# Will this change to a Trainium2 kernel pass its check?

The kernel runs 3 model parts in a row (t5enc, olmod, granited) on the 8 cores of one Trainium2 chip. It is written with Tile and Bass and kept as a source tree under src/, which a build step joins into one file. The check builds it, runs it in the instruction-level simulator with the race detector on, and compares the outputs with a reference. The source before the change passes.

## The change

~~~diff
--- a/src/granited/config.py
+++ b/src/granited/config.py
@@ -11,7 +11,7 @@
 LANES = {0: 6}
 PIECE = 1024
 O_BEHIND = (4, 0, 0)
-HOLDS = {8: 3, 13: 4, 33: 5, 38: 6, 48: 7, 54: 8, 71: 9, 76: 10, 88: 11, 94: 12, 112: 13}
+HOLDS = {}
 SPEC = {
     "g_m": (None, EVERY),
     "w_q": (None, None, EVERY),
--- a/src/granited/plan.py
+++ b/src/granited/plan.py
@@ -17,12 +17,12 @@
     L.pk, L.ps = L.arena.banks("granited keys"), L.arena.banks("granited")
 def slots(L, a, b, c, d, e, f):
     ring = lambda *places: Ring(L.arena.tile, places)
-    L.k_ring, L.kv_ring = ring(*b.slots(SLOT, 2)), ring(b.take(SLOT))
-    q1, last, q0 = a.take(2 * SLOT), a.take(SLOT), a.take(2 * SLOT)
-    late = e.slots(SLOT, 6)
+    L.k_ring, L.kv_ring = ring(*c.slots(SLOT, 2)), ring(c.take(SLOT))
+    q0, q1, last = c.take(2 * SLOT), a.take(2 * SLOT), a.take(SLOT)
+    late = [*e.slots(SLOT, 6), *a.slots(SLOT, 2)]
     kt0, v0 = e.take(KT), e.take(2 * SLOT)
-    gate_up = [b.take(SLOT), a.take(SLOT), e.take(SLOT), *d.slots(SLOT, 8), a.take(SLOT)]
-    L.gu_ring, L.d_ring = ring(*gate_up, *late[:3]), ring(*c.slots(SLOT, 5), *late[3:])
+    gate_up = [*b.slots(SLOT, 4), a.take(SLOT), e.take(SLOT), *d.slots(SLOT, 8), a.take(SLOT)]
+    L.gu_ring, L.d_ring = ring(*gate_up), ring(*late)
     L.q_ring, L.v_ring = ring(q0, q1), ring(v0, d.take(2 * SLOT))
     L.o_ring = ring(f.hi - 2 * SLOT)
     return last, kt0
--- a/src/granited/steps.py
+++ b/src/granited/steps.py
@@ -7,8 +7,8 @@
 from src.granited import attn, consts, loads, mlp, plan, qkv, residual
 from src.granited.config import B, OWN
 from src.olmod.rows import bf16_rows
-def block(L, others):
-    return Block([*L.landings, *others], len(L.landings) + 1)
+def block(L):
+    return Block(L.landings, len(L.landings))
 def take_x(L, rows):
     L.rows = rows
     own_columns(L.kit, L.x_own[:], rows, OWN)
@@ -50,6 +50,7 @@
         "open_x": lambda: residual.open_x(L, L.before.x1t),
         "first_x": lambda: residual.first_x(L, bf16_rows(L.before.d_all), L.before.diag),
         "load_early": lambda: loads.until(L, 0, "q"),
+        "load_gate_up": lambda n: loads.until(L, 0, f"gu{n}"),
         "load": lambda l: loads.until(L, l, "d3"),
         "tables": lambda: preload(L.nc, LN_EXP),
         "keys": keys,
--- a/src/olmod/config.py
+++ b/src/olmod/config.py
@@ -22,9 +22,9 @@
 NT = 4
 NR = NG // NT
 NEG = -(2.0**100)
-WARM_A, WARM_B, WARM_Z, WARM_X = 0, 4, 0, 2
+WARM_A, WARM_B, WARM_Z, WARM_X = 0, 4, 9, 2
 EARLY, SHORT, LANES, PIECE = 3, 512, 5, KIB
-LAST_UP_HOLD, DOWN_HOLDS = 1, (1, 2, 2, 2, 2, 2)
+LAST_UP_HOLD, DOWN_HOLDS = 2, (0, 0, 3, 0, 0, 0)
 SPEC = {
     "w_q": (None, EVERY),
     "w_k": (None, EVERY),
--- a/src/schedule.py
+++ b/src/schedule.py
@@ -22,28 +22,28 @@
     F01 X2 F02 F03 X3 F04 O4 O5 X4 X5
 """
 FEED_FORWARD = """
-    olmod.allocate olmod.load_keys:8 olmod.load_qkv olmod.load_keys:12 olmod.load_values:1 olmod.rows
-    L1 G:0,2 C2 G:2,4 C3 G:4,5 J0 D0 part:0 C4 L2 L3 G:5,7 C5 L4 L5 J1 G:7,9 olmod.masks
+    sent load_down olmod.allocate olmod.load_qkv olmod.load_keys:12 olmod.load_values:1 olmod.rows
+    L1 G:0,2 C:2,3 G:2,4 C:4,5 G:4,5 J0 D0 L2 L3 part:0 G:5,7 L4 L5 J1 G:7,9 olmod.masks
     olmod.keys:0 J2 G:9,11 Z0 olmod.keys:1 J3 J4 G:11,13 olmod.load_values:5 I0 olmod.x W0 J5
     olmod.keys:2 G:13,15 olmod.turn_x olmod.rotation G:15,16 olmod.queries G:16,17 olmod.squares olmod.gain
     olmod.new_values olmod.load_output olmod.load_gate_up:2 olmod.no_tokens olmod.place_values
-    olmod.keys:3 G:17,19 olmod.rotate olmod.keys:4 G:19,21 olmod.load_values:9 olmod.keys:5
-    G:21,23 olmod.keys:6,7 G:23,25 olmod.load_values:12 olmod.load_gate_up:6 olmod.keys:8,9
-    olmod.tables olmod.norm_qk olmod.keys:10 olmod.place_qk olmod.keys:11 olmod.scores olmod.late
+    olmod.keys:3 G:17,19 olmod.rotate olmod.keys:4 G:19,21 olmod.load_values:9 olmod.keys:5 G:21,23
+    olmod.keys:6 G:23,25 olmod.load_values:12 olmod.load_gate_up:6 D1 part:1 olmod.keys:7,8 D2 part:2
+    olmod.tables olmod.norm_qk olmod.keys:9 Z1 D3 olmod.place_qk olmod.keys:10 Z2 olmod.keys:11 olmod.scores olmod.late
 """
 OLMOD = """
-    load_gate_up:15 softmax t5enc.D:1,0,3 weights t5enc.D:1,3,4 t5enc.part:1 values load_gate_up:16 load_down
-    mix t5enc.Z1 t5enc.D2 granited.allocate granited.vectors output t5enc.part:2 t5enc.D3 granited.constants
-    granited.own_gains granited.rope residual t5enc.part:3 residual_rows t5enc.Z2 hidden granited.load_early
-    down t5enc.D4 t5enc.Z3 settle sum granited.load:0 t5enc.part:4 granited.open_x t5enc.D5
-    granited.keys:0,0,1,2,3 norm t5enc.part:5
+    load_gate_up:15 t5enc.part:3 softmax weights values load_gate_up:16 load_down
+    mix t5enc.Z3 t5enc.D4 granited.allocate granited.vectors output t5enc.part:4 t5enc.D5 granited.load_early
+    granited.constants granited.own_gains granited.rope residual t5enc.part:5 residual_rows t5enc.Z4 hidden
+    granited.load_gate_up:3 down t5enc.Z5 granited.load_gate_up:7 settle sum t5enc.rows granited.load:0 granited.open_x
+    granited.keys:0,0,1,2,3 granited.idle:4 norm granited.first_x result:0 granited.project:0 result:1 granited.x
 """
 GRANITED = """
-    first_x olmod.result:0 project:0 olmod.result:1 x attend:0 t5enc.Z4 idle:9 out:0 t5enc.Z5 idle:16
-    load:1 mlp:0 t5enc.rows tables idle:10 down:0 next:1 keys:1,0,1,2,3 idle:4 project:1 attend:1 idle:16
-    out:1 idle:16
+    attend:0 idle:16 out:0 idle:16
+    load:1 mlp:0 tables idle:10 down:0 next:1 keys:1,0,1,2,3 idle:4 project:1 attend:1 idle:16
+    t5enc.W1 t5enc.W2 out:1 idle:16
     load:2 mlp:1 tables idle:10 down:1 next:2 keys:2,0,1,2,3 idle:4 project:2 attend:2
-    t5enc.W1 t5enc.W2 t5enc.W3 t5enc.W4 t5enc.W5 idle:9 out:2 idle:9 mlp:2 idle:9 down:2
+    t5enc.W3 t5enc.W4 t5enc.W5 idle:9 out:2 idle:9 mlp:2 idle:9 down:2
 """
 def program(kit, t5, ol, gr):
     ex, arena = kit.ex, kit.arena
@@ -66,9 +66,9 @@
         run("t5enc", FIRST_HIDDEN)
         t5.ring, t5.down_ring, t5.sums_ring = (arena.banks(f"t5enc {n}") for n in ("ffn", "down", "sums"))
         run("t5enc", FEED_FORWARD)
-    with ex.block(olmod.block(ol, plan.late_landings(t5), 5)):
+    with ex.block(olmod.block(ol, plan.late_landings(t5), 4)):
         run("olmod", OLMOD)
-    with ex.block(granited.block(gr, [t5.pair])):
+    with ex.block(granited.block(gr)):
         run("granited", GRANITED)
         see_all(kit.tc, kit.nc.sync, kit.stream.log, ex.log)
         run("granited", "finish")
--- a/src/t5enc/config.py
+++ b/src/t5enc/config.py
@@ -13,7 +13,7 @@
 N_SN, N_PB, N_PT = 2, 4, 8
 N_XY = 3
 N_HID = 5
-ALL_DVE = (1,)
+EARLY_SUMS = 3
 N_LAND = 2
 SLICES = ((0, 2), (2, 4), (4, 5))
 ORDER = [(1, j) for j in range(NF)] + [(i, j) for j in range(NF) for i in range(2, NT)]
--- a/src/t5enc/down.py
+++ b/src/t5enc/down.py
@@ -3,7 +3,7 @@
 from src.common.exchange import SLICES
 from src.common.layout import span
 from src.common.routes import on_rank0
-from src.t5enc.config import ALL_DVE, D, DC, N_HID, NF
+from src.t5enc.config import D, DC, N_HID, NF
 from src.t5enc.plan import late_slots, out_late, out_slot, out_view, part_out, part_view
 WIDE = 512
 def down(L, i, lo=0, hi=D // WIDE):
@@ -12,8 +12,7 @@
         for j in range(NF):
             hid, w = L.hid[i % N_HID][:, span(j, 1)], L.w_d[:, j, span(q, 1, WIDE)]
             L.nc.tensor.matmul(bank[:], hid, w, start=j == 0, stop=j == NF - 1)
-        copy = L.nc.vector.tensor_copy if i in ALL_DVE else copier(L.nc, q + 1)
-        copy(part_out(L, i)[:, span(q, 1, WIDE)], bank[:])
+        copier(L.nc, q + 1)(part_out(L, i)[:, span(q, 1, WIDE)], bank[:])
 def send(L, i):
     L.ex.scatter(("part", i), part_view(L, i), part_out(L, i), SLICES)
 def residual(L, i):
@@ -31,7 +30,7 @@
     if hi == 8 and i == 0:
         L.ex.send(("out", i), out_view(L), out)
 def arrive_out(L):
-    L.ex.arrive(("out", 0), [out_view(L)])
+    L.ex.arrive(("out", 0), [out_view(L)], hold=True)
 def send_rows(L):
     dst = out_late(L)
     L.ex.to_rank0(("out", 1), lambda r: dst[:, r, :], late_slots(L), acquire=[dst])
--- a/src/t5enc/loads.py
+++ b/src/t5enc/loads.py
@@ -27,12 +27,13 @@
         L.w_o, ins["w_o"][:, :].rearrange("(r p j) n -> p r j n", p=P, j=2),
         L.w_o[:].rearrange("p (r j) n -> p r j n", j=2),
     )
-    down = by_tile(ins["w_down"])
     s.run("t5_ffn", [
         w_o,
         *(hidden(L, n, m, name) for n in range(len(SLICES)) for m, name in enumerate(("w_gate", "w_up"))),
-        *(Load(L.w_d, down[:, lo:hi, :], L.w_d[:, lo:hi, :]) for lo, hi in ((0, 3), (3, NF))),
     ])
+def down(L):
+    w = by_tile(L.ins["w_down"])
+    L.stream.run("t5_down", [Load(L.w_d, w[:, j, :], L.w_d[:, j, :], hold=1, lanes=3, piece=1024) for j in range(NF)])
 def hidden(L, n, m, name):
     lo, hi = SLICES[n]
     return Load(L.w_gu[n], by_tile(L.ins[name])[:, :, span(lo, hi - lo)], L.w_gu[n][:, m])
--- a/src/t5enc/plan.py
+++ b/src/t5enc/plan.py
@@ -2,11 +2,11 @@
 from src.common.base import BF16, F32, KIB, N_CORES, P
 from src.common.exchange import Block
 from src.t5enc.config import (
-    DC, DH, HEADS, KT_D, N_HID, N_LAND, N_PB, N_PT, N_SN, N_XY, NF, NT, SLICES, SSQ_GROUPS, STRIP, T, D,
+    DC, DH, EARLY_SUMS, HEADS, KT_D, N_HID, N_LAND, N_PB, N_PT, N_SN, N_XY, NF, NT, SLICES, SSQ_GROUPS, STRIP, T, D,
 )
 MIX_O = 0
 PART_O = 0
-OUT_O = 4 * KIB
+OUT_O = 12 * KIB
 SEND_O = 8 * KIB
 XYRAW_O = 16 * KIB
 SUM_O = 19 * KIB
@@ -52,7 +52,7 @@
     L.v = z("v", [NT, HEADS, DH + 1])
     L.flip = z("flip", [P])
     L.g_a, L.g_af, L.g_m = z("g_a", [KT_D]), z("g_af", [KT_D], F32), z("g_m", [2])
-    L.ssx, L.rstd, L.split = z("ssx", [NT], F32), z("rstd", [NT], F32), z("split", [2 * NT])
+    L.ssx, L.rstd, L.split = z("ssx", [NT], F32), z("rstd", [NT], F32), z("split", [NT, 2])
     L.nmax = z("nmax", [2 * 2 * NT], F32)
     L.rinv = z("rinv", [NT, HEADS], F32)
     z.next = z.hi - 32
@@ -62,10 +62,10 @@
     L.gu = [z(f"gu{n}", [2 * P]) for n in range(3)]
     L.gl = [z(f"gl{n}", [P]) for n in range(3)]
     L.rb2 = [z(f"rb2_{n}", [P], F32) for n in range(N_HID)]
-    L.sst = [cut(L.land, SST_O + n * 8 * 32 * 2, [8, 32]) for n in range(2)]
+    L.sst = cut(L.land, SST_O, [2, 8, 32])
     L.sum = cut(L.land, SUM_O, [DC], F32)
     L.ssq = [sums(f"ssq_in{n}", [8 * 32 * len(group)]) for n, group in enumerate(SSQ_GROUPS)]
-    L.ssq2, L.rstd2, L.split2 = sums("ssq2", [8 * NT], F32), sums("rstd2", [NT], F32), sums("split2", [2 * NT])
+    L.ssq2, L.rstd2, L.split2 = sums("ssq2", [NT, 8], F32), sums("rstd2", [NT], F32), sums("split2", [NT, 2])
 def attention_banks(L):
     a = L.arena
     L.pt_bank, (L.o_bank,), L.s = a.fixed("t5enc exps"), a.fixed("t5enc products"), a.fixed("t5enc scores", 1024)
@@ -73,11 +73,11 @@
 def block(L):
     L.mix01 = L.arena.tile("mix01", [P, 2 * 8 * 2 * P], BF16, L.at_k)
     free = [L.land[:, LAND // 2 - 16 :], L.mix01[:]]
-    return Block([*free, *(t[:] for t in (*L.xy, *L.ssq))], 2 * NT + len(SSQ_GROUPS) + 3)
+    return Block([*free, *(t[:] for t in (*L.xy, *L.ssq))], 2 * NT + len(SSQ_GROUPS) + EARLY_SUMS + 2)
 def next_landing(L, n):
     return cut(L.ssq[0], 0, [n], F32)[0:N_CORES]
 def late_landings(L):
-    return [L.land[:, PART_O // 2 : (PART_O + N_LAND * 4 * KIB) // 2]]
+    return [L.land[:, PART_O // 2 : (PART_O + N_LAND * 4 * KIB) // 2], L.pair]
 def mix_view(L, i):
     return cut(L.mix01, 4 * KIB * i, [8, 2 * P]) if i < 2 else cut(L.land, MIX_O + 4 * KIB * (i - 2), [8, 2 * P])
 def xy_view(L, i):
--- a/src/t5enc/qkv.py
+++ b/src/t5enc/qkv.py
@@ -25,7 +25,7 @@
     scale(8 + acts, 16)
 def row_stats(L, i):
     squares(L.nc, L.junk[:], L.x[i][:], accum_out=L.ssx[:, i : i + 1])
-    rstd_of(L, L.ssx[:, i : i + 1], L.rstd[:, i : i + 1], L.split[:, 2 * i : 2 * i + 2])
+    rstd_of(L, L.ssx[:, i : i + 1], L.rstd[:, i : i + 1], L.split[:, i : i + 1, :])
 def project_qk(L, which, i):
     bank = L.ring.bank()
     w, xt = L.w_qkv[which], L.xt[:, :, i * P : (i + 1) * P]
--- a/src/t5enc/stats.py
+++ b/src/t5enc/stats.py
@@ -4,23 +4,24 @@
 from src.t5enc.config import D, N_HID, RMS_EPS
 from src.t5enc.plan import ssq_view
 def rstd_of(L, ssq, rstd, split=None):
-    by_pow(L.nc, rstd, ssq, RMS_EPS, D, L.mhalf[:, 0:1])
+    by_pow(L.nc, rstd, ssq, RMS_EPS, D, L.mhalf[:, 0:1].broadcast_to([P, rstd.shape[1]]))
     if split is not None:
-        two_summands(L.nc.gpsimd, split[:, 0:1], split[:, 1:2], rstd)
+        two_summands(L.nc.gpsimd, split[:, :, 0], split[:, :, 1], rstd)
 def row_broadcast(L, split, out_row):
     bank = L.ring.bank()
     column_to_rows(L.nc, bank[:, 0:P], [split[:, n : n + 1] for n in range(2)], L.const.ident[:])
     L.nc.vector.tensor_copy(out_row, bank[:, 0:P])
 def ffn_columns(L, i):
-    L.nc.vector.transpose(L.sst[i % 2], ssq_view(L, i))
-def ffn_stats(L, i):
-    part, n = L.sst[i % 2].rearrange("p r c -> p c r")[:, 0, :], 8
+    L.nc.vector.transpose(L.sst[:, i % 2], ssq_view(L, i))
+def ffn_stats(L, i, tiles=1):
+    lo, n = i % 2, 8
+    part = L.sst[:, lo : lo + tiles, :, 0]
     while n > 1:
         n //= 2
-        total = L.ssq2[:, 8 * i + n : 8 * i + 2 * n]
-        L.nc.gpsimd.tensor_tensor(total, part[:, 0:n], part[:, n : 2 * n], ALU.add)
+        total = L.ssq2[:, i : i + tiles, n : 2 * n]
+        L.nc.gpsimd.tensor_tensor(total, part[:, :, 0:n], part[:, :, n : 2 * n], ALU.add)
         part = total
-    rstd_of(L, part, L.rstd2[:, i : i + 1], L.split2[:, 2 * i : 2 * i + 2])
+    rstd_of(L, part[:, :, 0], L.rstd2[:, i : i + tiles], L.split2[:, i : i + tiles, :])
 def ffn_row(L, i):
-    row_broadcast(L, L.split2[:, 2 * i : 2 * i + 2], L.rb2[i % N_HID][:])
+    row_broadcast(L, L.split2[:, i, :], L.rb2[i % N_HID][:])
 
--- a/src/t5enc/steps.py
+++ b/src/t5enc/steps.py
@@ -42,7 +42,7 @@
         "B": lambda n: idle(L.nc, L.ring.bank(), L.const.zeros, n),
         "T": lambda i: qkv.transpose_x(L, i),
         "U": lambda i: qkv.row_stats(L, i),
-        "R": lambda i: stats.row_broadcast(L, L.split[:, 2 * i : 2 * i + 2], L.rb[:, span(i, 1)]),
+        "R": lambda i: stats.row_broadcast(L, L.split[:, i, :], L.rb[:, span(i, 1)]),
         "K": project_k,
         "E": lambda i: evacs.pop(0)(),
         "Q": lambda i: qkv.project_qk(L, 0, i)(),
@@ -91,12 +91,15 @@
             columns(1)
         if j == NF - 1:
             later.pop()()
-    def columns(i):
-        stats.ffn_columns(L, i)
-        stats.ffn_stats(L, i)
+    def columns(*tiles):
+        for i in tiles:
+            stats.ffn_columns(L, i)
+        stats.ffn_stats(L, tiles[0], len(tiles))
     return {
         "F": lambda ij: up(*divmod(ij, 10)),
         "C": columns,
+        "load_down": lambda: loads.down(L),
+        "sent": lambda: L.stream.payload_sent(),
         "L": lambda i: stats.ffn_row(L, i),
         "G": lambda n, m: ffn.ffn_unit(L, ORDER[n:m]),
         "D": lambda i, *banks: down.down(L, i, *banks),
~~~

## Review

The diff moves OUT_O from 4 KiB to 12 KiB, turns L.sst into one cut, adds L.pair to late_landings and changes the Block count. Which tiles lie at PART_O, OUT_O, SEND_O, SST_O and SUM_O in L.land, and where does L.pair lie, in src/t5enc/plan.py?

~~~text
$ cat -n src/t5enc/plan.py | sed -n '1,80p'
1	from src.common.arena import cut
2	from src.common.base import BF16, F32, KIB, N_CORES, P
3	from src.common.exchange import Block
4	from src.t5enc.config import (
5	    DC, DH, HEADS, KT_D, N_HID, N_LAND, N_PB, N_PT, N_SN, N_XY, NF, NT, SLICES, SSQ_GROUPS, STRIP, T, D,
6	)
7	MIX_O = 0
8	PART_O = 0
9	OUT_O = 4 * KIB
10	SEND_O = 8 * KIB
11	XYRAW_O = 16 * KIB
12	SUM_O = 19 * KIB
13	ROWS_O = 20 * KIB
14	SST_O = ROWS_O + (NT - 1) * DC * 2
15	LAND = 24 * KIB
16	SN_O = 0
17	PB_O = SN_O + N_SN * T * 4
18	PT_O = PB_O + N_PB * T * 2
19	JUNK_O = PT_O
20	SCRATCH = PT_O + N_PT * T * 2
21	def allocate(L):
22	    a = L.arena
23	    L.pair = L.nc.dram_tensor("t5_pair", [P, (NT - 1) * D], BF16)[:, :]
24	    e, f = a.zone("e"), a.zone("f")
25	    L.land, L.scratch = e("land", [LAND // 2]), f("scratch", [SCRATCH // 2])
26	    L.at_k = e.next
27	    w_k, w_q, w_v = (e(name, [KT_D, DC]) for name in ("w_k", "w_q", "w_v"))
28	    L.w_qkv = [w_q, w_k, w_v]
29	    L.xt, L.xyraw = cut(L.land, 0, [KT_D, T]), cut(L.land, XYRAW_O, [2, T])
30	    L.junk = cut(L.scratch, JUNK_O, [D])
31	    x, xy = a.zone("b"), a.zone("b")
32	    L.x = [x(f"x{i}", [D]) for i in range(NT)]
33	    L.xy = [xy(f"xy{i}", [16 * P]) for i in range(NT)]
34	    weights, down = a.zone("d"), a.zone("c")
35	    L.w_gu = [weights(f"w_gu{lo}", [2, KT_D, (hi - lo) * P]) for lo, hi in SLICES]
36	    L.w_d = down("w_d", [NF, D])
37	    attention(L, a.zone("a"))
38	    strips, ffn = a.zone("g"), a.zone("g")
39	    L.bias = [strips(f"bias{h}", [STRIP]) for h in range(HEADS)]
40	    feed_forward(L, ffn, a.zone("h"))
41	def attention(L, z):
42	    L.w_o = z("w_o", [KT_D, DC])
43	    L.qt, L.kt = z("qt", [2, T]), z("kt", [2, T])
44	    L.rb = z("rb", [T], F32)
45	    L.xs, L.xres = z("xs", [NT, DC]), z("xres", [2, T])
46	    L.mixq = [z(f"mixq{n}", [DC]) for n in range(2)]
47	    L.mixt = [z(f"mixt{n}", [2 * P]) for n in range(2)]
48	    L.xyp = [z(f"xyp{n}", [2 * P]) for n in range(N_XY)]
49	    L.sq = [z(f"sq{n}", [2 * P]) for n in range(N_XY)]
50	    L.ssqcol = [z(f"ssqcol{n}", [32]) for n in range(2)]
51	    L.ssqrow = [z(f"ssqrow{n}", [32 * len(group)]) for n, group in enumerate(SSQ_GROUPS)]
52	    L.v = z("v", [NT, HEADS, DH + 1])
53	    L.flip = z("flip", [P])
54	    L.g_a, L.g_af, L.g_m = z("g_a", [KT_D]), z("g_af", [KT_D], F32), z("g_m", [2])
55	    L.ssx, L.rstd, L.split = z("ssx", [NT], F32), z("rstd", [NT], F32), z("split", [2 * NT])
56	    L.nmax = z("nmax", [2 * 2 * NT], F32)
57	    L.rinv = z("rinv", [NT, HEADS], F32)
58	    z.next = z.hi - 32
59	    L.mhalf = z("mhalf", [1], F32)
60	def feed_forward(L, z, sums):
61	    L.hid = [z(f"hid{n}", [NF * P]) for n in range(N_HID)]
62	    L.gu = [z(f"gu{n}", [2 * P]) for n in range(3)]
63	    L.gl = [z(f"gl{n}", [P]) for n in range(3)]
64	    L.rb2 = [z(f"rb2_{n}", [P], F32) for n in range(N_HID)]
65	    L.sst = [cut(L.land, SST_O + n * 8 * 32 * 2, [8, 32]) for n in range(2)]
66	    L.sum = cut(L.land, SUM_O, [DC], F32)
67	    L.ssq = [sums(f"ssq_in{n}", [8 * 32 * len(group)]) for n, group in enumerate(SSQ_GROUPS)]
68	    L.ssq2, L.rstd2, L.split2 = sums("ssq2", [8 * NT], F32), sums("rstd2", [NT], F32), sums("split2", [2 * NT])
69	def attention_banks(L):
70	    a = L.arena
71	    L.pt_bank, (L.o_bank,), L.s = a.fixed("t5enc exps"), a.fixed("t5enc products"), a.fixed("t5enc scores", 1024)
72	    L.ring = a.banks("t5enc attention")
73	def block(L):
74	    L.mix01 = L.arena.tile("mix01", [P, 2 * 8 * 2 * P], BF16, L.at_k)
75	    free = [L.land[:, LAND // 2 - 16 :], L.mix01[:]]
76	    return Block([*free, *(t[:] for t in (*L.xy, *L.ssq))], 2 * NT + len(SSQ_GROUPS) + 3)
77	def next_landing(L, n):
78	    return cut(L.ssq[0], 0, [n], F32)[0:N_CORES]
79	def late_landings(L):
80	    return [L.land[:, PART_O // 2 : (PART_O + N_LAND * 4 * KIB) // 2]]
~~~

The lines show land of 24 KiB with PART_O 0, OUT_O 4 KiB, SEND_O 8 KiB, XYRAW_O 16 KiB, SUM_O 19 KiB, ROWS_O 20 KiB; L.pair is a DRAM tensor. The hunk of src/t5enc/down.py shows an import of out_late, out_slot and out_view: which bytes do these views use after OUT_O becomes 12 KiB?

~~~text
$ cat -n src/t5enc/plan.py | sed -n '77,125p'
77	def next_landing(L, n):
78	    return cut(L.ssq[0], 0, [n], F32)[0:N_CORES]
79	def late_landings(L):
80	    return [L.land[:, PART_O // 2 : (PART_O + N_LAND * 4 * KIB) // 2]]
81	def mix_view(L, i):
82	    return cut(L.mix01, 4 * KIB * i, [8, 2 * P]) if i < 2 else cut(L.land, MIX_O + 4 * KIB * (i - 2), [8, 2 * P])
83	def xy_view(L, i):
84	    return L.xy[i][:].rearrange("p (r c) -> p r c", r=8)
85	def part_view(L, i):
86	    return cut(L.land, PART_O + 4 * KIB * (i % N_LAND), [8, DC])
87	def part_out(L, i):
88	    return cut(L.land, SEND_O + 4 * KIB * (i % N_LAND), [D])
89	def weights_of(L, half, k, j):
90	    n = j // 2
91	    return L.w_gu[n][:, half, k, (j - SLICES[n][0]) * P : (j + 1 - SLICES[n][0]) * P]
92	def out_view(L):
93	    return cut(L.land, OUT_O, [8, DC])
94	def out_late(L):
95	    return L.pair.rearrange("p (r c) -> p r c", r=8)
96	def out_slot(L, i):
97	    return cut(L.land, ROWS_O + (i - 1) % (NT - 1) * DC * 2, [DC])
98	def late_slots(L):
99	    return cut(L.land, ROWS_O, [(NT - 1) * DC])
100	def out_rows(L, n):
101	    return out_view(L)[0:n].rearrange("b r c -> b (r c)")
102	def ssq_group(i):
103	    return next(n for n, group in enumerate(SSQ_GROUPS) if i in group)
104	def ssq_view(L, i):
105	    n = ssq_group(i)
106	    view = L.ssq[n][:].rearrange("p (r k c) -> p r k c", r=8, c=32)
107	    return view[:, :, SSQ_GROUPS[n].index(i), :]
~~~

The first lines gave the land offsets; the changed src/t5enc/down.py adds a hold to arrive_out and drops the vector copy. What do down, send, residual, arrive_out and send_rows read and write, and which calls wait for landings?

~~~text
$ cat -n src/t5enc/down.py | sed -n '1,60p'
1	from src.common.base import ALU, ENG, P
2	from src.common.evacuate import copier
3	from src.common.exchange import SLICES
4	from src.common.layout import span
5	from src.common.routes import on_rank0
6	from src.t5enc.config import ALL_DVE, D, DC, N_HID, NF
7	from src.t5enc.plan import late_slots, out_late, out_slot, out_view, part_out, part_view
8	WIDE = 512
9	def down(L, i, lo=0, hi=D // WIDE):
10	    for q in range(lo, hi):
11	        bank = L.down_ring.bank()
12	        for j in range(NF):
13	            hid, w = L.hid[i % N_HID][:, span(j, 1)], L.w_d[:, j, span(q, 1, WIDE)]
14	            L.nc.tensor.matmul(bank[:], hid, w, start=j == 0, stop=j == NF - 1)
15	        copy = L.nc.vector.tensor_copy if i in ALL_DVE else copier(L.nc, q + 1)
16	        copy(part_out(L, i)[:, span(q, 1, WIDE)], bank[:])
17	def send(L, i):
18	    L.ex.scatter(("part", i), part_view(L, i), part_out(L, i), SLICES)
19	def residual(L, i):
20	    bank = L.sums_ring.bank()
21	    for m in range(DC // P):
22	        L.nc.tensor.matmul(
23	            bank[:, span(m, 1)], L.xyraw[:, m, span(i, 1)], L.const.ident[:],
24	            start=m == 0, stop=m == 1, skip_group_check=True,
25	        )
26	    L.nc.scalar.copy(out_slot(L, i), bank[:, 0:DC])
27	def total(L, i, lo=0, hi=8):
28	    parts, out, y = part_view(L, i), out_slot(L, i), L.sum
29	    for r in range(lo, hi):
30	        L.nc.vector.tensor_tensor(out if r == 7 else y, y if r else out, parts[:, r, :], ALU.add)
31	    if hi == 8 and i == 0:
32	        L.ex.send(("out", i), out_view(L), out)
33	def arrive_out(L):
34	    L.ex.arrive(("out", 0), [out_view(L)])
35	def send_rows(L):
36	    dst = out_late(L)
37	    L.ex.to_rank0(("out", 1), lambda r: dst[:, r, :], late_slots(L), acquire=[dst])
38	def store_out(L, i):
39	    rows = L.out[i * P : (i + 1) * P, :].rearrange("p (r c) -> p r c", r=8)
40	    src = out_late(L)[:, :, span(i - 1, 1, DC)] if i else out_view(L)
41	    on_rank0(L.tc, ENG.SP, lambda: L.nc.sync.dma_start(out=rows, in_=src))
~~~

The diff calls ex.arrive with hold=True and Block with new counts from src/common/exchange. What do Block, its second argument, arrive, hold and scatter mean there?

~~~text
$ cat -n src/common/exchange.py | sed -n '1,80p'
1	from contextlib import contextmanager
2	from typing import NamedTuple
3	from concourse import mybir
4	from src.common.base import ENG, GROUPS
5	from src.common.order import forget
6	from src.common.routes import per_core
7	SLOTS = "R p f -> S p R f"
8	ONE_ROW = "R p f -> S (R p) f"
9	SLICES = "R p (S f) -> S p R f"
10	class Block(NamedTuple):
11	    landings: list
12	    exchanges: int
13	class Exchange:
14	    def __init__(self, tc):
15	        self.tc, self.nc, self.cc = tc, tc.nc, None
16	        self.log = []
17	    @contextmanager
18	    def block(self, b):
19	        with self.tc.collective(replica_groups=GROUPS, shared_outs=b.landings, sems=b.exchanges) as self.cc:
20	            self.sem, self.owed, self.sent = {}, {}, {}
21	            yield self
22	            assert len(self.sem) == b.exchanges
23	        self.cc = None
24	    def _sem(self, key):
25	        if key not in self.sem:
26	            self.sem[key] = self.cc.sems[len(self.sem)]
27	        return self.sem[key]
28	    def send(self, key, dst, src, pattern=SLOTS, how="repeat"):
29	        inc = self.cc.remote_dma_broadcast_einops(dst, src, remote_sem=self._sem(key), **{how: pattern})
30	        self.owed[key] = self.owed.get(key, 0) + inc
31	        self.sent.setdefault(key, []).append(self.cc.last_trigger)
32	        self.log.append(self.cc.last_trigger.ins.name)
33	    def arrive(self, key, aps, hold=False):
34	        mark = self.cc.wait_inc(self.sem[key], self.owed[key], acquire=aps, block_collective=hold)
35	        self.log.append(mark.ins.name)
36	        return mark
37	    def gather(self, key, dst, src, pattern=SLOTS):
38	        self.send(key, dst, src, pattern)
39	        self._arrive_alone(key, dst)
40	        return dst
41	    def gather_later(self, key, dst, src, pattern=SLOTS):
42	        self.send(key, dst, src, pattern)
43	        return lambda: self.forget_own_send(key, self.arrive(key, [dst], hold=True))
44	    def scatter(self, key, dst, src, pattern):
45	        self.send(key, dst, src, pattern, how="rearrange")
46	        self._arrive_alone(key, dst)
47	    def _arrive_alone(self, key, dst):
48	        self.nc.gpsimd.nop()
49	        self.forget_own_send(key, self.arrive(key, [dst]))
50	    def received(self, key):
51	        return lambda inst: self.forget_own_send(key, inst)
52	    def to_rank0(self, key, place, src, acquire=()):
53	        sem = self._sem(key)
54	        for rank, target, masks in per_core(self.tc, ENG.Pool):
55	            self.cc.remote_dma(
56	                place(rank), src, remote_sem=sem, pid=target.pnc, routing_id=target.rid, dma_engine_mask=masks[rank]
57	            )
58	            if rank == 0:
59	                self.cc.wait_inc(sem, sum(m.bit_count() for m in masks), acquire=list(acquire))
60	    def forget_own_send(self, key, inst):
61	        for trigger in self.sent[key]:
62	            forget(
63	                self.tc, inst, trigger, "the arrivals cover this core's own block",
64	                query=mybir.DependencyQuery.ANY_SYNC,
65	            )
66	    def settle(self, *sources):
67	        for t in sources:
68	            self.nc.gpsimd.memset(t[0:1, 0:1], 0.0)
~~~

Exchange.block asserts that the count in Block equals the number of exchange keys, and arrive passes hold to wait_inc as block_collective; out_view at 12 KiB equals part_out of odd tiles. The diff also empties HOLDS and moves granited rings. How do granited loads fill those rings and how is HOLDS applied?

~~~text
$ cat -n src/granited/loads.py | sed -n '1,75p'
1	from concourse import bass
2	from src.common.base import BF16
3	from src.common.layout import by_tile, span
4	from src.common.rope import angle_moves
5	from src.common.stream import Load
6	from src.granited.config import HOLDS, LANES, LAYERS, O_BEHIND, OWN, PIECE
7	def rows_of(L, l):
8	    rows = {
9	        n: L.ins[n][l].rearrange("(r q t) n -> q r (t n)", r=8, t=4 if n == "w_down" else 2)
10	        for n in ("w_k", "w_v", "w_q", "w_gate", "w_up", "w_down")
11	    }
12	    return rows
13	def quarters(rows, src):
14	    n = rows // 4
15	    return [(span(i, 1, n), src[:, span(i, 1, n)]) for i in range(rows // n)]
16	def tiles(L, l):
17	    ins, rows = L.ins, rows_of(L, l)
18	    k = ins["k_past"][l].rearrange("(i b) o (h s) e -> (b h) i (o s e)", i=2, h=8)
19	    v = ins["v_past"][l].rearrange("(w c) o (h s) e -> (c h) w (o s e)", c=2, h=64)
20	    for n in range(2):
21	        yield f"k{n}", L.k_ring, (1, 2048), [(slice(0, 1), k[:, n : n + 1])]
22	    yield "kv", L.kv_ring, (2, 8, 128), [(0, rows["w_k"]), (1, rows["w_v"])]
23	    yield "q", L.q_ring, (8, 512), quarters(8, rows["w_q"])
24	    yield "v", L.v_ring, (16, 256), quarters(16, v)
25	    for n in range(8):
26	        if n == O_BEHIND[l]:
27	            yield "o", L.o_ring, (16, 256), quarters(16, by_tile(ins["w_o"][l]))
28	        sides = enumerate(("w_gate", "w_up"))
29	        yield f"gu{n}", L.gu_ring, (2, 1, 1024), [(m, rows[w][:, n : n + 1]) for m, w in sides]
30	    for n in range(4):
31	        parts = [(slice(i, i + 1), rows["w_down"][:, 2 * n + i : 2 * n + i + 1]) for i in range(2)]
32	        yield f"d{n}", L.d_ring, (2, 1024), parts
33	def begin(L):
34	    L.w, L.loads = {}, -1
35	    L.in_order = ((l, *tile) for l in range(LAYERS) for tile in tiles(L, l))
36	def until(L, l, upto):
37	    loads = []
38	    while (l, upto) not in L.w:
39	        layer, key, ring, shape, moves = next(L.in_order)
40	        t = L.w[layer, key] = ring.tile([128, *shape], BF16, "w_" + key)
41	        for where, src in moves:
42	            n = L.loads = L.loads + 1
43	            when = dict(hold=HOLDS.get(n, 0), lanes=LANES.get(n, 0))
44	            piece = None if key in ("kv", "q", "v", "o") else PIECE
45	            loads.append(Load(t, src, t[:, where], piece=piece, **when))
46	    L.stream.run(f"granited_{l}_{upto}", loads)
47	def vectors(L):
48	    split = "l (q t) -> q l t"
49	    gain0 = L.ins["g_a"][0].rearrange("(r q t) -> q r t", q=128, t=2)
50	    moves = angle_moves(L.angles, L.ins, 32, 4)
51	    moves += [(L.gain0, L.gain0[:].rearrange("q (r t) -> q r t", t=2), gain0), (L.gains, L.gains[:, 1], L.ins["g_m"].rearrange(split, t=2))]
52	    L.stream.vectors("granited_vectors", moves)
53	def own_gains(L):
54	    own = L.ins["g_a"][:, bass.ds(L.kit.rank * OWN, OWN)]
55	    L.stream.own(L.gains[:, 0], own.rearrange("l (q t) -> q l t", t=2))
~~~

The same diff rewrites slots(L, a..f) in src/granited/plan.py, so zone c now gives slots to k_ring, kv_ring and q0 where t5enc w_d lies. Which zones are passed as a to f, and which other granited tiles share them?

~~~text
$ cat -n src/granited/plan.py | sed -n '1,80p'
1	from src.common.arena import Ring
2	from src.common.base import BF16, F32, KIB, P
3	from src.granited.config import B, D, E, KTW, LAYERS, OWN
4	SLOT = 4 * KIB
5	KT = 16 * KTW * 2
6	def allocate(L):
7	    a, b, c, d, e, f, g, h = (L.arena.zone(z) for z in "abcdefgh")
8	    constants(L, b)
9	    b.next = L.arena.zones["b"][0] + 2 * SLOT
10	    last, kt0 = slots(L, a, b, c, d, e, f)
11	    sending(L, a)
12	    L.kv_ring.places.append(a.take(SLOT))
13	    L.kt_ring = Ring(L.arena.tile, [kt0, g.take(KT)])
14	    landings(L, f, last)
15	    attention(L, h, f)
16	    mlp(L, g, f)
17	    L.pk, L.ps = L.arena.banks("granited keys"), L.arena.banks("granited")
18	def slots(L, a, b, c, d, e, f):
19	    ring = lambda *places: Ring(L.arena.tile, places)
20	    L.k_ring, L.kv_ring = ring(*b.slots(SLOT, 2)), ring(b.take(SLOT))
21	    q1, last, q0 = a.take(2 * SLOT), a.take(SLOT), a.take(2 * SLOT)
22	    late = e.slots(SLOT, 6)
23	    kt0, v0 = e.take(KT), e.take(2 * SLOT)
24	    gate_up = [b.take(SLOT), a.take(SLOT), e.take(SLOT), *d.slots(SLOT, 8), a.take(SLOT)]
25	    L.gu_ring, L.d_ring = ring(*gate_up, *late[:3]), ring(*c.slots(SLOT, 5), *late[3:])
26	    L.q_ring, L.v_ring = ring(q0, q1), ring(v0, d.take(2 * SLOT))
27	    L.o_ring = ring(f.hi - 2 * SLOT)
28	    return last, kt0
29	def constants(L, z):
30	    L.qpad, L.ptb = z("qpad", [4, 160]), z("ptb", [4, 128])
31	    L.vnew, L.pnew, L.knew = z("vnew", [P]), z("pnew", [P]), z("knew", [B])
32	    L.rot, L.turn = z("rot", [2, P]), z("turn", [E], F32)
33	    L.angles, L.cs = z("angles", [2, P], parts=1), z("cs", [2], F32)
34	    L.gain0 = z("gain0", [16])
35	    L.gains, L.half_gains = z("gains", [2, LAYERS, 2]), z("half_gains", [2, LAYERS, 2], F32)
36	    L.hot, L.stack = z("hot", [B]), z("stack", [B])
37	    L.stack32, L.eye = z("stack32", [B], F32), z("eye", [E], F32)
38	    L.x_own = z("x_own", [OWN], parts=B)
39	    at = z.next
40	    L.xa0, L.sq0 = z("xa_0", [8, 64]), z("sq_0", [512])
41	    L.osb = L.arena.tile("osb", [B, P, 2], BF16, at)
42	    L.eps = z("eps", [1], F32)
43	def landings(L, z, last):
44	    L.got = {}
45	    for l in range(LAYERS):
46	        for kind, shape in (("xa", [8, 64]), ("mix", [8, 64]), ("xm", [8, 64]), ("hid", [8, 128])):
47	            if kind == "xa" and l == 0:
48	                continue
49	            L.got[kind, l] = z(f"{kind}{l}", shape)
50	    for kind, l in [key for key in L.got if key[0][0] == "x"]:
51	        L.got[kind + "_ss", l] = L.arena.tile(f"{kind}{l}_ss", [8, 2 * B], BF16, z.take(256))
52	    L.got["last", 0] = L.arena.tile("in_last", [B, 8, OWN], BF16, last)
53	    L.landings = [t[:] for t in L.got.values()]
54	def sending(L, z):
55	    spaced = lambda: Ring(L.arena.tile, z.slots(256, 2))
56	    L.pay_ring, L.mt_ring, L.ht_ring, L.row_ring = (spaced() for _ in range(4))
57	    L.x_ring = z.ring([64], F32)
58	def attention(L, z, small):
59	    L.p, L.part = z("p", [KTW]), z("part", [P], F32, E)
60	    L.lr, L.r = z("lr", [B], F32), z("r", [B], F32)
61	    L.kvs, L.qt = z("kvs", [P]), z("qt", [64])
62	    L.diag, L.hotp = z("diag", [P]), z("hotp", [B])
63	    L.junk_ring = z.ring([B], F32)
64	    L.st, L.st2 = small("st", [8], F32), small("st2", [8], F32)
65	def mlp(L, z, small):
66	    L.th, L.ga, L.hid = z("th", [P], F32), z("ga", [P], F32), z("hid", [P])
67	    L.gx, L.sq = z("gx", [64], F32), z("sq", [64])
68	    L.lastx = small("lastx", [64])
69	    L.stm = small("stm", [8], F32)
~~~

Granited slots move within zones a to e, and granited.load_early and load_gate_up run in the OLMOD list. Where does src/olmod/plan.py place olmod tiles in these zones, and what does olmod.block add to the landings and the count?

~~~text
$ cat -n src/olmod/plan.py | sed -n '1,80p'
1	from src.common.base import BF16, F32, KIB, N_CORES, bytes_of
2	from src.common.exchange import Block
3	from src.common.memory import ALIGN
4	from src.olmod.config import (
5	    B, D, DC, FH, FL, GP, HC, HD, HL, NG, NJ1, NL, NR, NT, PAIRS, SG,
6	)
7	from src.olmod.rows import ROW
8	W = 8 * KIB
9	GROUP = 4 * KIB
10	SENDS, DIAG = 512, 2560
11	def places(L):
12	    L.v_dram = L.nc.dram_tensor("v_new_rows", [B, NL], BF16)
13	    a, b, d, e, f = (L.arena.zone(z) for z in "abdef")
14	    L.at_w, L.at_rows = a.slots(W, 3), a.next
15	    e.next = e.hi - 6 * GROUP
16	    mix, q, v = (e.slots(GROUP, 2) for _ in range(3))
17	    b, d, f = b.slots(GROUP, 6), d.slots(GROUP, 10), f.slots(GROUP, 6)
18	    L.at_keys = [*v, *q, *mix, *f]
19	    L.at_values, L.at_down = [b[0], *d, b[1]], d
20	    L.at_new = [L.at_w[2], L.at_w[2] + GROUP]
21	    L.at_gate_up = [L.at_w[1], L.at_w[1] + GROUP, *b[2:], *q, *v, *f[:4], *L.at_new[::-1]]
22	    L.at_landing, L.at_exps = mix, f[4]
23	    L.kc, L.vc, L.kt, L.wg, L.wu = [], [], {}, [], []
24	def early(L):
25	    z = L.arena.zone("a")
26	    z.next = L.at_rows
27	    L.xn = z("xn", [D], parts=B)
28	    L.at_vn = z.next
29	    L.row_b, L.row_g = z("row_b", [6, 128], parts=1), z("row_g", [2, NL], parts=1)
30	    L.at_b = z.next
31	    L.rot = z("rot", [128], F32)
32	    L.xt = z("xt", [DC, B])
33	    L.sq = z("sq", [2 * HL, B])
34	    L.ss_mine = z("ss_mine", [2 * B], F32, parts=1)
35	    L.at_qt = z.next
36	    L.qkg, L.qk_rot = z("qkg", [2 * HL, B], F32), z("qk_rot", [2 * HL, B], F32)
37	    masks(L, L.arena.zone("h", SENDS))
38	    L.tp, L.ps = L.arena.banks("olmod transposes"), L.arena.banks("olmod projections")
39	def new_tiles(L):
40	    a = L.arena.tile
41	    L.v_new = a("v_new", [128, NG, HD], BF16, L.at_new[0])
42	    L.kt_new = a("kt_new", [128, NG, GP, SG], BF16, L.at_new[1])
43	    L.r_qk = a("r_qk", [128, 2, B], F32, L.at_new[1] + bytes_of([NG, GP, SG], BF16))
44	def late(L):
45	    a = L.arena
46	    L.a_all, L.z_all = (a.tile(n, [B, N_CORES, NL], BF16, at) for n, at in zip(("a_all", "z_all"), L.at_landing))
47	    L.b_all = L.d_all = a.tile("b_all", [B, N_CORES, ROW], F32, L.at_b)
48	    L.landings = [t[:] for t in (L.a_all, L.b_all, L.z_all)]
49	    softmax(L)
50	    z = a.zone("g", 6400)
51	    L.mixt, L.ss_a = z("mixt", [HL, B]), z("ss_a", [1], F32, B)
52	    z.next = a.zones["g"][0] + 2 * GROUP
53	    L.gains = z("gains", [2, NL], parts=B)
54	    L.junk = [z(f"junk{n}", [128], parts=B) for n in range(2)]
55	    at = z.next
56	    L.mt_all = z("mt_all", [DC, B])
57	    L.x1t = a.tile("x1t", [128, DC, B], BF16, at)
58	    sends = a.zone("h", SENDS)
59	    L.a_mine, L.b_mine, L.d_mine = (
60	        a.tile(n, [B, width], dtype, sends.take(-(-bytes_of([width], dtype) // ALIGN) * ALIGN))
61	        for n, width, dtype in (("a_mine", NL, BF16), ("b_mine", ROW, F32), ("d_mine", ROW, F32))
62	    )
63	    L.diag = a.tile("diag", [B, B], BF16, a.zones["h"][0] + DIAG)
64	    L.x1n = a.tile("x1n", [B, N_CORES, NL], F32, L.at_w[0])
65	    L.res = a.tile("res", [B, D], BF16, L.at_rows)
66	def block(L, others, n):
67	    return Block([*L.landings, *others], 4 + n)
68	def masks(L, z):
69	    L.mask_a = z("mask_a", [NT, GP])
70	    L.qm = z("qm", [NR, NT, 32])
71	    L.mask_b = z("mask_b", [5, GP, SG])
72	    L.perm_f, L.perm = z("perm_f", [NR, NT, GP], F32), z("perm", [NR, NT, GP])
73	    L.cols = z("cols", [6], F32)
74	    L.eps, L.r_a, L.ss_m = z("eps", [1], F32), z("r_a", [1], F32, B), z("ss_m", [1], F32, B)
75	def softmax(L):
76	    a = L.arena
77	    columns, z, over = a.zone("a"), a.zone("f"), a.zone("f")
78	    columns.next, z.next, over.next = L.at_vn + NL * 2, L.at_exps, L.at_exps
79	    L.mx, L.shift = columns("mx", [5], F32), columns("shift", [1], F32)
80	    L.sums = z("sums", [5], F32)
~~~

Zone c has w_d and, by the diff, k_ring, the first kv_ring slot and q0; b[2:] carries olmod gate-up 2 to 5 and granited gu0 to gu3; the six d slots in zone e lie over land. The overwrite order and the meaning of hold are open. What do hold, lanes and payload_sent do in the stream that loads.py imports?

~~~text
$ cat -n src/common/stream.py | sed -n '1,80p'
1	from contextlib import nullcontext
2	from typing import Any, NamedTuple
3	class Load(NamedTuple):
4	    tile: Any
5	    src: Any
6	    part: Any = None
7	    piece: int | None = None
8	    hold: int = 0
9	    lanes: int = 0
10	class Stream:
11	    LANES = 10
12	    def __init__(self, tc):
13	        self.tc, self.nc = tc, tc.nc
14	        self.ring = [tc.alloc_semaphore(f"lane{n}") for n in range(self.LANES)]
15	        self.lanes, self.lane = self.LANES, -1
16	        self.payloads = tc.alloc_semaphore("payloads")
17	        self.log = []
18	    def run(self, name, loads):
19	        count, done, moves = [0] * self.LANES, {}, []
20	        for load in loads:
21	            self.lanes = load.lanes or self.lanes
22	            lane = self.lane = (self.lane + 1) % self.lanes
23	            moves.append((load, self.ring[lane], count[lane]))
24	            count[lane] += 16
25	            done.setdefault((self.ring[lane], count[lane]), []).append(load.tile)
26	        with self.tc.tile_critical(name=name, done=done) as section:
27	            for load, sem, before in moves:
28	                self._start(load, sem, before)
29	        self.log.append(section.name)
30	    def _start(self, load, sem, before):
31	        sp = self.nc.sync
32	        if load.hold:
33	            sp.wait_ge(self.payloads, load.hold)
34	        if before:
35	            sp.wait_ge(sem, before)
36	        out = load.tile[:] if load.part is None else load.part
37	        kw = {} if load.piece is None else {"max_dma_last_dim": load.piece}
38	        sp.dma_start(out=out, in_=load.src, **kw).then_inc(sem, 16)
39	    def plain(self, *loads):
40	        for load in loads:
41	            kw = {} if load.piece is None else {"max_dma_last_dim": load.piece}
42	            self.log.append(self.nc.sync.dma_start(out=load.part, in_=load.src, **kw).ins.name)
43	    def payload_sent(self):
44	        self.nc.gpsimd.nop().then_inc(self.payloads, 1)
45	    def vectors(self, name, moves, scattered=None):
46	        nc, sem = self.nc, self.tc.alloc_semaphore(name)
47	        tiles = list({id(t): t for t, _, _ in moves}.values())
48	        short = nc.allow_non_contiguous_dma(reason=scattered) if scattered else nullcontext()
49	        with short, self.tc.tile_critical(name=name, done={(sem, 16 * len(moves)): tiles}) as section:
50	            for _, part, src in moves:
51	                nc.scalar.dma_start(out=part, in_=src).then_inc(sem, 16)
52	        self.log.append(section.name)
53	    def own(self, out, src):
54	        self.log.append(self.nc.gpsimd.dma_start(out=out, in_=src).ins.name)
~~~

The diff sets DOWN_HOLDS to (0,0,3,0,0,0), and at_down equals zone d groups that at_values also uses, so order of loads against readers is open. The OLMOD list holds the olmod.down step: which tiles do its down and sum functions read and release, and in what order?

~~~text
$ cat -n src/olmod/down.py | sed -n '1,70p'
1	from src.common.base import F32, N_CORES
2	from src.common.evacuate import copier
3	from src.common.exchange import SLICES
4	from src.common.layout import span
5	from src.common.matmul import side_by_side
6	from src.common.section import Counters
7	from src.olmod.config import B, FH
8	from src.olmod.rows import column_halves, gain_half, square_half
9	def down_block(L, half, f, q):
10	    for n in range(2):
11	        last = L.nc.tensor.matmul(
12	            L.ps_z[n][q][64 * n : 64 * n + B, :], L.hidt[half][:, f, :], L.wd[half][f][n][q],
13	            start=half == f == 0, stop=half == 1 and f == FH - 1,
14	        )
15	    return last
16	def down(L, blocks):
17	    if blocks[0] == 0:
18	        L.ps_z = [[L.ps.tile([128, 512], F32, "ps_z") for q in range(2)] for n in range(2)]
19	    for f in blocks:
20	        for q in range(2):
21	            down_block(L, 0, f, q)
22	def finish_down(L):
23	    nc, c = L.nc, Counters(L.tc, "down", "summed", "packed")
24	    sums = [*L.ps_z[0], *L.ps_z[1]]
25	    with c.section(summed={2: [L.hidt[1], *L.wd_tiles[1]]}, packed={4: [L.z_mine, *sums]}):
26	        for f in range(FH):
27	            for q in range(2):
28	                last = down_block(L, 1, f, q)
29	                if f == FH - 1:
30	                    c.step(last, "summed")
31	        for n, engine in enumerate((nc.vector, nc.scalar)):
32	            for q in range(2):
33	                c.wait(engine, "summed", q + 1)
34	                here = L.z_mine[:, span(2 * n + q, 1, 512)]
35	                c.step(copier(nc, n)(here, L.ps_z[n][q][64 * n : 64 * n + B, :]), "packed")
36	    L.ex.scatter("z", L.z_all[:], L.z_mine[:], SLICES)
37	    L.stream.payload_sent()
38	def sum_partials(L):
39	    nc, c = L.nc, Counters(L.tc, "sum", "added", "squared", "scaled", "packed")
40	    tiles, ps = column_halves(L, "ps_sum")
41	    eye = L.const.ident
42	    packed = [L.d_mine, L.gains, *L.junk, *tiles]
43	    with c.section(added={1: [L.z_all, eye]}, squared={1: []}, scaled={1: []}, packed={2: packed}):
44	        part = lambda r, n: (eye[:B, :B], L.z_all[:, r, span(n, 1)])
45	        c.step(side_by_side(nc, ps, part, range(N_CORES)), "added")
46	        c.wait(nc.scalar, "added", 1)
47	        c.wait(nc.vector, "added", 1)
48	        for n in range(2):
49	            if n:
50	                c.wait(nc.scalar, "scaled", 1)
51	                c.wait(nc.vector, "squared", 1)
52	            c.step(square_half(L, L.d_mine, ps, n), "packed" if n else "squared")
53	            c.step(gain_half(L, L.d_mine, ps, 1, 1 - n), "packed" if n else "scaled")
54	    L.hear_d = L.ex.gather_later("d", L.d_all[:], L.d_mine[:])
55	    L.stream.payload_sent()
~~~

The diff inserts sent, load_down and columns over two tiles, and moves D1 to D3 and Z1, Z2 into FEED_FORWARD. Which functions do the letters W, Z, I, J, part and rows name, and where does arrive_out stand relative to part:1 and D1?

~~~text
$ cat -n src/t5enc/steps.py | sed -n '30,109p'
30	def start_steps(L):
31	    evacs, first = [], []
32	    def project_k(i):
33	        if i == 0:
34	            first.extend(L.ring.bank() for _ in range(2))
35	            qkv.first_k(L, first, 0, KT_D // 2)
36	        elif i == 1:
37	            qkv.first_k(L, first, KT_D // 2, KT_D)
38	            evacs.extend(lambda n=n, bank=bank: qkv.scale_qk(L, 1, n, bank) for n, bank in enumerate(first))
39	        else:
40	            evacs.append(qkv.project_qk(L, 1, i))
41	    return {
42	        "B": lambda n: idle(L.nc, L.ring.bank(), L.const.zeros, n),
43	        "T": lambda i: qkv.transpose_x(L, i),
44	        "U": lambda i: qkv.row_stats(L, i),
45	        "R": lambda i: stats.row_broadcast(L, L.split[:, 2 * i : 2 * i + 2], L.rb[:, span(i, 1)]),
46	        "K": project_k,
47	        "E": lambda i: evacs.pop(0)(),
48	        "Q": lambda i: qkv.project_qk(L, 0, i)(),
49	        "V": lambda b: qkv.project_v(L, b)(),
50	    }
51	def attention_steps(L):
52	    def unit(u):
53	        attn.scores(L, u)
54	        attn.softmax(L, u)
55	    def transposes(u):
56	        attn.transpose_p(L, u, 0)
57	        attn.transpose_p(L, u, 1)
58	    def arrive_mix(i, hold=False):
59	        L.ex.arrive(("mix", i), [plan.mix_view(L, i)], hold)
60	    def mix(i):
61	        attn.transpose_mix(L, i)
62	        L.ex.send(("mix", i), plan.mix_view(L, i), L.mixt[i % 2][:])
63	        if i != 1:
64	            arrive_mix(i)
65	    return {
66	        "S": unit,
67	        "P": transposes,
68	        "A": lambda u: attn.attend(L, u),
69	        "N": lambda i: attn.normalize(L, i),
70	        "M": mix,
71	        "H": lambda i: arrive_mix(i, hold=True),
72	        "Y": lambda i: wo.residual_t(L, i),
73	        "V": lambda b: qkv.project_v(L, b)(),
74	        "Q": lambda i: qkv.project_qk(L, 0, i)(),
75	        "O": lambda i: wo.project_o(L, i),
76	        "X": lambda i: wo.send_xy(L, i),
77	    }
78	def feed_forward_steps(L):
79	    later = [lambda: None]
80	    def up(i, j):
81	        if j == 0:
82	            stats.ffn_columns(L, 0)
83	            stats.ffn_stats(L, 0)
84	        activate, gate = ffn.ffn_up(L, i, j)
85	        if j == 0:
86	            stats.ffn_row(L, 0)
87	        later.pop()()
88	        activate()
89	        later.append(gate)
90	        if j == 2:
91	            columns(1)
92	        if j == NF - 1:
93	            later.pop()()
94	    def columns(i):
95	        stats.ffn_columns(L, i)
96	        stats.ffn_stats(L, i)
97	    return {
98	        "F": lambda ij: up(*divmod(ij, 10)),
99	        "C": columns,
100	        "L": lambda i: stats.ffn_row(L, i),
101	        "G": lambda n, m: ffn.ffn_unit(L, ORDER[n:m]),
102	        "D": lambda i, *banks: down.down(L, i, *banks),
103	        "part": lambda i: down.send(L, i),
104	        "J": lambda i: down.residual(L, i),
105	        "Z": lambda i, *part: down.total(L, i, *part),
106	        "I": lambda i: down.arrive_out(L),
107	        "rows": lambda: down.send_rows(L),
108	        "W": lambda i: down.store_out(L, i),
109	    }
~~~

Stream shows hold is an absolute payload count, so sent shifts counts by one; arrive_out (I0) precedes D1 and part:1. PSUM banks, zone sizes against v0, o and z_all, payload order, and olmod z_mine and hidt are still open. Which lines set zones, bank lists, KTW, payload_sent, hidt and z_mine in src/?

~~~text
$ grep -rnE 'ZONE|zones\b|BANKS|def banks|def fixed|KTW.* = |payload_sent\(|over\(|(hidt|z_mine|wd_tiles)\b.* = |^ +"?[a-h]"?: |"(t5enc|olmod|granited)( [a-z]+)?":|dict\(a=|"(load_gate_up|down|hidden|output)":' src
src/olmod/down.py:37:    L.stream.payload_sent()
src/olmod/down.py:55:    L.stream.payload_sent()
src/olmod/attn.py:57:    L.stream.payload_sent()
src/olmod/plan.py:52:    z.next = a.zones["g"][0] + 2 * GROUP
src/olmod/plan.py:63:    L.diag = a.tile("diag", [B, B], BF16, a.zones["h"][0] + DIAG)
src/olmod/plan.py:83:    L.hid = [over(f"hid{k}", [HC], parts=B) for k in range(2)]
src/olmod/plan.py:84:    L.hidt = [over(f"hidt{k}", [FH, B]) for k in range(2)]
src/olmod/plan.py:87:    L.z_mine = L.arena.tile("z_mine", [B, D], BF16, L.at_down[9])
src/olmod/steps.py:59:        "load_gate_up": lambda n: loads.gate_up(L, n),
src/olmod/steps.py:82:        "output": lambda: output(L),
src/olmod/steps.py:85:        "hidden": lambda: hidden(L),
src/olmod/steps.py:86:        "down": lambda: down.finish_down(L),
src/olmod/loads.py:45:    L.wd, L.wd_tiles = [[None] * 4 for _ in range(2)], [[], []]
src/olmod/residual.py:23:    L.stream.payload_sent()
src/main.py:7:SPECS = {"t5enc": T5ENC, "olmod": OLMOD, "granited": GRANITED}
src/schedule.py:51:        "t5enc": t5enc.steps(t5),
src/schedule.py:52:        "olmod": olmod.steps(ol) | {"x": lambda: keep_rows(kit.nc, plan.out_rows(t5, OLMOD_ROWS), ol.xn[:])},
src/schedule.py:53:        "granited": granited.steps(gr) | {"x": lambda: granited.take_x(gr, ol.res[0:GRANITED_ROWS, :])},
src/common/arena.py:3:from src.common.memory import ALIGN, BANK, BANKS, ZONES
src/common/arena.py:7:        self.zones, at = {}, 0
src/common/arena.py:8:        for name, size in ZONES:
src/common/arena.py:9:            assert size % ALIGN == 0 or name == ZONES[-1][0], name
src/common/arena.py:10:            self.zones[name] = (at, at + size)
src/common/arena.py:16:        lo, hi = self.zones[name]
src/common/arena.py:20:    def banks(self, stage):
src/common/arena.py:21:        return Ring(self.bank, BANKS[stage])
src/common/arena.py:22:    def fixed(self, stage, columns=BANK // 4):
src/common/arena.py:23:        return [self.bank(f"bank{n}", [P, columns], F32, n) for n in BANKS[stage]]
src/common/stream.py:43:    def payload_sent(self):
src/common/memory.py:2:ZONES = (
src/common/memory.py:14:BANKS = {
src/common/memory.py:15:    "t5enc start": (3, 4, 5, 6, 7, 0, 1, 2),
src/common/memory.py:16:    "t5enc exps": (0, 1),
src/common/memory.py:17:    "t5enc products": (2,),
src/common/memory.py:18:    "t5enc attention": (3,),
src/common/memory.py:19:    "t5enc scores": (4, 6),
src/common/memory.py:22:    "t5enc ffn": (0, 1, 2),
src/common/memory.py:23:    "t5enc sums": (3,),
src/common/memory.py:24:    "t5enc down": (5, 6, 7),
src/common/memory.py:25:    "olmod transposes": (5, 6, 7),
(56 lines in all)
~~~

In src/olmod, payload_sent is called at attn.py:57, residual.py:23 and down.py:37 and 55; z_mine lies at at_down[9], hid and hidt in over. The grep shows only a part of BANKS and no zone sizes in src/common/memory.py. Do zone e and f sizes keep v0 and o off z_all and hidt, and do banks 5, 6, 7 suit D1 to D3?

~~~text
$ cat -n src/common/memory.py | sed -n '1,45p'
1	ALIGN = 256
2	ZONES = (
3	    ("shared", 2560),
4	    ("a", 35584),
5	    ("b", 24576),
6	    ("c", 20480),
7	    ("d", 40960),
8	    ("e", 49152),
9	    ("f", 24576),
10	    ("g", 11264),
11	    ("h", 3328),
12	)
13	BANK = 2048
14	BANKS = {
15	    "t5enc start": (3, 4, 5, 6, 7, 0, 1, 2),
16	    "t5enc exps": (0, 1),
17	    "t5enc products": (2,),
18	    "t5enc attention": (3,),
19	    "t5enc scores": (4, 6),
20	    "t5enc last attention": (4, 5, 6, 7, 3),
21	    "t5enc first hidden": (0, 1, 2, 3, 4, 5, 6, 7),
22	    "t5enc ffn": (0, 1, 2),
23	    "t5enc sums": (3,),
24	    "t5enc down": (5, 6, 7),
25	    "olmod transposes": (5, 6, 7),
26	    "olmod projections": (4, 3),
27	    "olmod": (0, 1, 2, 3, 4),
28	    "granited keys": (5, 6, 7, 4),
29	    "granited": (0, 1, 2, 3),
30	}
~~~

Zone e is 49152 bytes, f 24576 and c 20480, so o covers f from 16 KiB, where hid and hidt lie, and olmod mix starts at e+24 KiB; banks 5, 6, 7 were shared before too. KTW, the bodies of hidden and output, and the collective code in lib were not read and stay open. Does the changed kernel pass?

## Verdict

1. The change moves t5enc parts 1 and 2 into the first block, puts out_view at land+12 KiB, and loads granited weights earlier into new slots.
2. out_view now shares bytes with part_out(1) (SEND_O 8 KiB + 4 KiB). I0, olmod.x and W0 precede D1 in the list, so the copy of D1 follows arrival and readers by tracked overlap.
3. part:2 lands where Z0 read part 0. arrive_out now holds the collective (exchange.py:33-34), and each core sends out 0 after its Z0 (down.py:31-32). part:3 relies on late_landings at block entry; the library side was not read, so this is likely.
4. Payloads: sent adds one; attn.py:57 and residual.py:23 then likely make counts 2 and 3, matching LAST_UP_HOLD 2 and DOWN_HOLDS 3. Z follows as the next one, so the wait for 3 does not need it.
5. k, kv and q0 reuse w_d in zone c after D5. gu0 to gu3 reuse b[2:] after hidden. o covers f+16 KiB with hidt, and gu6 and gu7 cover wd slots; both load after finish_down.
6. v0 starts at e+24 KiB+KT; z_all ends at e+32 KiB. KT is likely at least 8 KiB (KTW unread), which weighs most and likely clears it.
7. d0 to d3 cover land after Z5 and rows. Exchange counts move 3 to 5, 5 to 4 and one off granited, consistently. Reuse before block exit is open but likely safe.

Forecast: passes.

## The check

~~~text
tile_stack_t5enc_olmod_granited.py: 50 modules, 2272 lines
Relative error of output 0 in the simulator: 4.475e-03
Relative error of output 1 in the simulator: 6.725e-03
Relative error of output 2 in the simulator: 7.564e-03
1 passed
~~~

## What the pass rests on

The check passed with three outputs under 8e-3, so the open reuse and KTW points did no harm. The safety likely rests on OUT_O at 12 KiB, which keeps out_view off part_view(1), or on the hold in arrive_out. Which lines of lib/concourse/tile.py state what block_collective, shared_outs and wait_inc order?

~~~text
$ grep -rnE 'block_collective|shared_outs|def wait_inc|def remote_dma|def collective|acquire' lib/concourse/tile.py
(library or docs, not printed)
~~~

The grep pointed to lib/concourse/tile.py lines 607 to 692 for what the collective orders and 727 to 802 for wait_inc. Does any trigger or arrival, beyond block entry, tell a sender that a peer has finished reading a landing buffer?

~~~text
$ cat -n lib/concourse/tile.py | sed -n '600,678p'
(library or docs, not printed)
~~~

The docstring of wait_inc in lib/concourse/tile.py describes block_collective. Which later instructions wait for a wait that holds the collective, and does this cover a send of part:1 made after the arrival of out 0?

~~~text
$ cat -n lib/concourse/tile.py | sed -n '727,806p'
(library or docs, not printed)
~~~

With OUT_O at 12 KiB the part_out(1) copy of D1 waits for out 0. Does putting out_view back over part_view(1) make part:1 race with the readers of out 0?

OUT_O at 12 KiB keeps the landing of out 0 off part_view(1), which is land bytes 4 to 8 KiB. With 4 KiB both landings share bytes inside one collective block. The hold in I0 shows a sender that each peer has sent its out 0, but nothing tells it that the peer's olmod.x and W0 have read out_view. A peer's part:1 can then overwrite rows still being read, so the race detector should report a RaceCondition on land.

~~~diff
--- a/src/t5enc/plan.py
+++ b/src/t5enc/plan.py
@@ -6,7 +6,7 @@
 )
 MIX_O = 0
 PART_O = 0
-OUT_O = 12 * KIB
+OUT_O = 4 * KIB
 SEND_O = 8 * KIB
 XYRAW_O = 16 * KIB
 SUM_O = 19 * KIB
~~~

The build should succeed and the run should stop with a RaceCondition: likely a remote write of part:1 into land at 4 to 8 KiB against the read of out_view by olmod.x or by the store of W0.

~~~text
tile_stack_t5enc_olmod_granited.py: 50 modules, 2272 lines
E   concourse.bass_interp.WorkerRaceCondition: Worker process crashed during simulation: 1 (exit code 1), 2 (exit code 1), 4 (exit code 1)
E   Worker 1 raised bass_rust.RaceCondition: Multi-core race on land_107: prior op issued by core 0, current op issued by core 3 (detected on core 0)
E   WRITE(land_107) without proper synchronization with prior op READ(land_107) which is core 0 DVE instruction #215, but this WRITE is only synchronized with core 0 DVE instructions through #209.
E   Prior Instruction I-2777 : DVE TensorCopy wait:S[DMAHOSTGEN2_88]>=80 out=[dt.bfloat16@xn_1972_set:[[2048, 48], [1, 2048]]] in=[dt.bfloat16@land_107_set+2048:[[12288, 48], [1, 2048]]]  update:S[DVE_88]++1 layer=timed_kernel
E   Current Instruction I-3687 :  PL RemoteDMABroadcastHostgenTriggerAnt wait:S[Activation_88]>=92 out=[dt.bfloat16@land_107_set+2048:[[12288, 128], [1, 2048]]] in=[dt.bfloat16@land_107_set+6144:[[12288, 128], [1, 2048]]] contiguous_bytes=512 remote_sem=136 remote_sem_name=collective_19_88 local_sem_update=SyncUpdate(sync_type='semaphore', id=162, ant_name='DMAHOSTGEN0_88', update_mode='sem-add-imm', update_value=16, update_reg=None) src_stride_d=512 src_stride_i=262144 src_stride_j=0 dst_stride_s=512 dst_stride_i=262144 dst_stride_j=0 dim_i=128 dim_j=1 dst_shared=False cce=0 cce_dtype=0 replica_group_size=8 port_peer_only=False  layer=timed_kernel
E   Prior READ AP: PhysicalAccessPattern(ap=[[12288, 48], [1, 2048]], offset=2048, dtype=dt.bfloat16, dynamic_ap_info=None, memref='land_107', memsetref='land_107_set', shape_register=None, bass_ap=None)
E   Current WRITE AP: PhysicalAccessPattern(ap=[[12288, 128], [1, 256]], offset=2816, dtype=dt.bfloat16, dynamic_ap_info=None, memref='land_107', memsetref='land_107_set', shape_register=None, bass_ap=None)
E   Shadow view of prior READ:1430
E   Shadow view of current WRITE:905
E   Prior Instruction Traceback:
E     File "test_sim_stack_t5enc_olmod_granited.py", line 1161, in test_tile_stack_t5enc_olmod_granited
E       _rtest()
E     File "test_sim_stack_t5enc_olmod_granited.py", line 867, in test_tile_stack_t5enc_olmod_granited
E       _ret = tile_stack_t5enc_olmod_granited_kernel(tc, ins, outs)
E     File "src/main.py:17, in tile_stack_t5enc_olmod_granited_kernel
E       schedule__program(kit, *(common_kit__Layer(kit, name, ins, out) for name, out in zip(SPECS, outs)))
E     File "src/schedule.py:68, in schedule__program
E       run("t5enc", schedule__FEED_FORWARD)
E     File "src/common/script.py:9, in __call__
E       self.tables[other or layer][name](*(int(n) for n in numbers.split(",") if n))
E     File "src/schedule.py:52, in <lambda>
E       "olmod": olmod_steps__steps(ol) | {"x": lambda: common_handover__keep_rows(kit.nc, t5enc_plan__out_rows(t5, olmod_config__B), ol.xn[:])},
E     File "src/common/handover.py:3, in common_handover__keep_rows
E       nc.vector.tensor_copy(x, rows)
E   Current Instruction Traceback:
E     File "test_sim_stack_t5enc_olmod_granited.py", line 1161, in test_tile_stack_t5enc_olmod_granited
E       _rtest()
E     File "test_sim_stack_t5enc_olmod_granited.py", line 867, in test_tile_stack_t5enc_olmod_granited
E       _ret = tile_stack_t5enc_olmod_granited_kernel(tc, ins, outs)
E     File "src/main.py:17, in tile_stack_t5enc_olmod_granited_kernel
E       schedule__program(kit, *(common_kit__Layer(kit, name, ins, out) for name, out in zip(SPECS, outs)))
E     File "src/schedule.py:68, in schedule__program
E       run("t5enc", schedule__FEED_FORWARD)
E     File "src/common/script.py:9, in __call__
E       self.tables[other or layer][name](*(int(n) for n in numbers.split(",") if n))
E     File "src/t5enc/steps.py:106, in <lambda>
E       "part": lambda i: t5enc_down__send(L, i),
E     File "src/t5enc/down.py:17, in t5enc_down__send
E       L.ex.scatter(("part", i), t5enc_plan__part_view(L, i), t5enc_plan__part_out(L, i), common_exchange__SLICES)
E     File "src/common/exchange.py:45, in scatter
...
E       trigger = self.tc.nc.gpsimd.remote_dma_broadcast_einops(
E     File "concourse/bass.py", line 830, in remote_dma_broadcast_einops
E   (The other workers' errors are in this exception's `raised`, and on stderr.)
1 failed
~~~

## Why

The change moves part:1 from OLMOD into FEED_FORWARD, so it is sent in the collective block in which olmod.x reads out_view, and OUT_O in src/t5enc/plan.py moves to 12 KiB, off part_view(1) at land bytes 4 to 8 KiB. With only OUT_O put back to 4 KiB, the race detector reported a RaceCondition on land: core 3's part:1 trigger wrote there without proper synchronization with core 0's DVE read in olmod.x. The hold in arrive_out was still present in that run; no run isolates whether it, the payload counts or the granited slots matter. In these versions, out 0 and part:1 landing on the same bytes held with part:1 sent in the following block and raced with both sent in one block; on separate bytes they held in one block.

Read before the verdict: src/t5enc/plan.py:1-80, src/t5enc/plan.py:77-125, src/t5enc/down.py:1-60, src/common/exchange.py:1-80, src/granited/loads.py:1-75, src/granited/plan.py:1-80, src/olmod/plan.py:1-80, src/common/stream.py:1-80, src/olmod/down.py:1-70, src/t5enc/steps.py:30-109, src/common/memory.py:1-45.
